# Will this change to a Trainium2 kernel pass its check?

The kernel runs 3 model parts in a row (electra, cnx2, lstm) on the 8 cores of one Trainium2 chip. It is written with Tile and Bass and kept as a source tree under src/, which a build step joins into one file. The check builds it, runs it in the instruction-level simulator with the race detector on, and compares the outputs with a reference. The source before the change passes.

## The change

~~~diff
--- a/src/cnx2/layer.py
+++ b/src/cnx2/layer.py
@@ -4,8 +4,8 @@
 def run(env, s, loads):
     h_mail, y_mail = ([Mail(env, f"c_{n}{h}") for h in range(2)] for n in "hy")
     z_mail = Mail(env, "c_z")
-    def load(n, mail):
-        env.stream.issue(s, [loads.pop(0) for _ in range(min(n, len(loads)))], gate=(mail.arrived, mail.arrived.n))
+    def load(mail):
+        env.stream.issue(s, loads.pop(0), gate=(mail.sent, mail.sent.n))
     s.meet(env.nc.scalar, env.nc.vector)
     for b in range(2):
         conv.norm(env, s, conv.conv(env, s, b, lambda k: k % 4 if b == 0 else k))
@@ -16,13 +16,13 @@
         prepare.fold_up(env, s, b)
         if b == 0:
             prepare.diagonals(env, s, 1, 0, 2)
-        load(2 if b == 0 else 5, h_mail[1])
+        load(h_mail[1])
         if b == 1:
             s.need(env.nc.gpsimd, "c_hall1")
             leave.share(env, s)
         ffn.up(env, s, b)
         response.share(env, s, b, z_mail)
-        load(2 if b == 0 else 4, z_mail)
+        load(z_mail)
         if b == 0:
             prepare.diagonals(env, s, 1, 2, 4)
         response.scale(env, s)
@@ -30,7 +30,8 @@
         if b == 0:
             prepare.diagonals(env, s, 1, 4, 7)
         finish.add(env, s, b == 1)
-        load(4 if b == 0 else 0, y_mail[1])
+        if b == 0:
+            load(y_mail[1])
     for h in range(2):
         s.need(env.nc.gpsimd, f"c_y1{h}")
         m = h_mail[h].send(env, env.arena["y1all"][:, h, :, :], env.arena["c_y1"][:, h, :], "repeat", "R p f -> S p R f")
--- a/src/electra/attend.py
+++ b/src/electra/attend.py
@@ -85,6 +85,7 @@
     b = mail.send(env, a["e_mixR"][:, :, WIN:KEEP], windows(mix[:], A_AT, A_ROWS, 8, A_ROWS), "rearrange", "R e S t -> S e R t")
     tables.warm(env, s, Act.Sqrt)
     s.note("e_mixR", (mail.arrived, b))
+    s.note("e_mix_sent", (mail.sent, mail.sent.n))
     mail.close(s, ["e_mixR"], ["e_mixT"])
     s.done(pe, pe.n, "e_qT", "e_kT", "e_v", "e_p", "e_pT")
     s.done(dve, dve.n, "e_max", "e_sum", "e_bv32", "e_mixT")
--- a/src/electra/layer.py
+++ b/src/electra/layer.py
@@ -1,22 +1,21 @@
 from src.cnx2 import prepare as cnx2
 from src.electra import attend, ffn, leave, loads, qkv, rows
 from src.lstm import prepare as lstm
-def run(env, s, behind_mix, by_act, by_pool):
+def run(env, s, behind_mix, by_pool):
     issue, groups = env.stream.issue, env.stream.issue_groups
     env.stream.hold(env.nc.sync, "e_wv")
     issue(s, loads.second(env))
     env.read_core_index("sp")
     qkv.run(env, s)
     attend.run(env, s)
-    issue(s, loads.third(env) + behind_mix(), gate=s.board["e_mixR"][0])
-    env.read_core_index("act")
+    issue(s, loads.w_down(env, 1) + behind_mix(), gate=s.board["e_mix_sent"][0])
     rows.between(env, s)
+    groups(s, env.nc.gpsimd, by_pool(0))
     marks = rows.mix_out(env, s)
     hid = ffn.up(env, s, marks)
-    groups(s, env.nc.scalar, by_act())
     cnx2.cols(env, s, 1, (2, 0))
     lstm.initial(env, s, (2, 1))
-    groups(s, env.nc.gpsimd, by_pool())
+    groups(s, env.nc.gpsimd, by_pool(1))
     cnx2.diagonals(env, s, 0, 3, 7)
     leave.turn(env, s, ffn.down(env, s, hid))
 
--- a/src/electra/loads.py
+++ b/src/electra/loads.py
@@ -19,13 +19,13 @@
     a, ins = env.arena, env.ins
     up = ins["electra_w_up"].rearrange("(k p) c -> p k c", p=128)
     return [Load("e_wo", a["e_wo"][:], ins["electra_w_o"].rearrange("(h e) d -> e h d", e=64)),
-            *[Load("e_wup", a["e_wup"][:, :, 512 * g:512 * g + 512], up[:, :, 512 * g:512 * g + 512]) for g in range(4)]]
+            *[Load("e_wup", a["e_wup"][:, :, 512 * g:512 * g + 512], up[:, :, 512 * g:512 * g + 512]) for g in range(4)], *w_down(env, 0)]
 def residual(env):
     x, res, pid = env.ins["electra_x"], env.arena["e_res"], env.pid["pool"]
     return [Load("e_res", res[0:WIN - HALO, :], x[bass.ds(pid * B_ROWS + 253, WIN - HALO), :]),
             Load("e_res", res[WIN - HALO:WIN, :], x[bass.ds((pid * B_ROWS + 304) % 640, HALO), :]),
             Load("e_res", res[WIN:KEEP, :], x[bass.ds(pid * A_ROWS, A_ROWS), :])]
-def third(env):
-    a, down = env.arena, env.ins["electra_w_down"].rearrange("(k p) c -> p k c", p=128)
-    return [Load("e_wdown", a["e_wdown"][:, :, 256 * h:256 * h + 256], down[:, :, 256 * h:256 * h + 256]) for h in range(2)]
+def w_down(env, half):
+    a, down, cols = env.arena, env.ins["electra_w_down"].rearrange("(k p) c -> p k c", p=128), slice(256 * half, 256 * half + 256)
+    return [Load("e_wdown", a["e_wdown"][:, :, cols], down[:, :, cols])]
 
--- a/src/lstm/layer.py
+++ b/src/lstm/layer.py
@@ -13,17 +13,15 @@
 TAIL = ["2.project", "2.share_x", "1.up2", "1.down", "2.stats", "x 1.share_parts", "2.turn", "2.up", "2.down",
         "2.share_parts", "1.total", "1.share_out", "2.total", "2.share_out"]
 SENDS = ("share_x", "share_parts", "share_out")
-LOADS = (3, 2, 2, 1, 1)
 def run(env, s, loads):
     mails = {n: Mail(env, f"l_{n}") for n in ("x", "p0", "p1", "o0", "o1", "o2")}
     posts, rec = [Post(env, s, g, mails["x"], mails[f"p{g % 2}"], mails[f"o{g}"]) for g in range(3)], Recurrence(env, s)
-    env.stream.issue(s, [loads.pop(0) for _ in range(6)], gate=s.board["y1all1"][0])
     tables.warm(env, s, Act.Sigmoid)
     rows.gather(env, s)
     for i in range(STEPS):
         step(env, s, rec, posts, i)
-        if i < len(LOADS):
-            env.stream.issue(s, [loads.pop(0) for _ in range(min(LOADS[i], len(loads)))], gate=(rec.mails[i % 2].arrived, rec.arrived[i + 1]))
+        if loads:
+            env.stream.issue(s, loads.pop(0), gate=(rec.mails[i % 2].sent, rec.mails[i % 2].sent.n))
         if i == 8:
             rec.mails[0].arrived.hold(env.nc.sync, rec.arrived[9])
     assert not loads
--- a/src/schedule.py
+++ b/src/schedule.py
@@ -25,9 +25,11 @@
     with section(env, "main") as s:
         start(env, s)
         thin = lambda queue, a, b: lloads.w_back(env, queue)[a:b]
-        electra.run(env, s, lambda: cloads.weights(env, 0) + cloads.weights(env, 1) + thin("sp", 0, 24) + lloads.initial(env),
-                    lambda: thin("act", 24, 30), lambda: thin("pool", 30, 48))
-        pauses = lloads.w_in(env) + lloads.mlp_small(env) + lloads.mlp(env)
+        electra.run(env, s, lambda: cloads.weights(env, 0)[0:1] + thin("sp", 0, 24) + lloads.initial(env),
+                    lambda i: thin("pool", *((24, 34), (34, 48))[i]))
+        w_in, mlp = lloads.w_in(env), lloads.mlp(env)
+        pauses = [cloads.weights(env, 0)[1:] + cloads.weights(env, 1)[0:1] + w_in[0:2], cloads.weights(env, 1)[1:] + w_in[2:4],
+                  w_in[4:8] + lloads.mlp_small(env) + mlp[0:6], mlp[6:12], mlp[12:17], mlp[17:18], mlp[18:19]]
         cnx2.run(env, s, pauses)
         posts = lstm.run(env, s, pauses)
         banks = [b[:] for b in env.arena.banks]
~~~

## Review

The diff moves the gates of weight loads from mail.arrived to mail.sent and moves part of w_back to the gpsimd queue. Where are Mail, sent, issue, issue_groups and the thin loads defined, and which lines in src/ wait on or increment sent?

~~~text
$ grep -rnE 'class Mail|\.sent\b|def issue|issue_groups|def w_back|read_core_index|e_wdown|class Stream|def hold|e_mix_sent|pid\[' src
src/electra/layer.py:5:    issue, groups = env.stream.issue, env.stream.issue_groups
src/electra/layer.py:8:    env.read_core_index("sp")
src/electra/layer.py:12:    env.read_core_index("act")
src/electra/plan.py:5:    ("e_wup", (128, 4, 2048), BF16), ("e_wdown", (128, 16, D), BF16),
src/electra/ffn.py:54:        env.stream.hold(nc.tensor, "e_wdown", first=half + 1)
src/electra/ffn.py:59:            mm = nc.tensor.matmul(ps, lhsT=a["e_hid"][:, k, :], rhs=a["e_wdown"][:, k, HALF * half:HALF * half + HALF], start=k == 0, stop=k == 15)
src/electra/ffn.py:67:    s.done(pe, pe.n, "e_hid", "e_wdown")
src/electra/loads.py:24:    x, res, pid = env.ins["electra_x"], env.arena["e_res"], env.pid["pool"]
src/electra/loads.py:30:    return [Load("e_wdown", a["e_wdown"][:, :, 256 * h:256 * h + 256], down[:, :, 256 * h:256 * h + 256]) for h in range(2)]
src/cnx2/ffn.py:49:        mail[0].sent.hold(e, mail[0].sent.n)
src/cnx2/ffn.py:50:        mail[1].sent.hold(e, mail[1].sent.n)
src/schedule.py:13:    nc, groups = env.nc, env.stream.issue_groups
src/schedule.py:19:    env.read_core_index("pool")
src/common/lines.py:9:    def hold(self, engine, mark):
src/common/stream.py:6:class Stream:
src/common/stream.py:10:    def issue(self, s, loads, gate=None):
src/common/stream.py:20:    def issue_groups(self, s, eng, *groups):
src/common/stream.py:30:    def hold(self, engine, *names, first=None):
src/common/constants.py:25:    m = s.pool(env.nc.gpsimd.tensor_copy(out=env.arena["edge"][:], in_=env.arena["edges"][:, bass.ds(env.pid["pool"], 2)]))
src/common/env.py:14:    def read_core_index(self, queue):
src/common/env.py:15:        self.pid[queue] = {"sp": self.nc.sync, "act": self.nc.scalar, "pool": self.nc.gpsimd}[queue].partition_id()
src/common/exchange.py:3:class Mail:
src/common/exchange.py:6:        self.sent = Line(env.tc, f"{name}_out", env.nc.gpsimd.remote_dma_broadcast_local_sem_inc)
src/common/exchange.py:7:        env.transfers += [self.arrived, self.sent]
src/common/exchange.py:9:        env.nc.gpsimd.remote_dma_broadcast_einops(dst, src, self.arrived.sem, self.sent.sem, sizes=sizes or None, **{kind: pattern})
src/common/exchange.py:11:        self.sent.n += self.sent.step
src/common/exchange.py:15:        s.done(self.sent, self.sent.n, *src)
src/lstm/recur.py:56:        mail.sent.hold(nc.vector, mail.sent.n)
src/lstm/post.py:27:        src = a["l_y1r"][:, g, bass.ds(self.env.pid["pool"] % 4 * UNITS, UNITS)]
src/lstm/post.py:65:        self.note("x_sent", mail.sent, mail.sent.n)
src/lstm/post.py:154:        self.note("p_sent", self.p_mail.sent, self.p_mail.sent.n)
src/lstm/post.py:155:        self.s.done(self.p_mail.sent, self.p_mail.sent.n, "l_psend")
src/lstm/post.py:175:        self.note("o_sent", self.o_mail.sent, self.o_mail.sent.n)
src/lstm/post.py:176:        self.s.done(self.o_mail.sent, self.o_mail.sent.n, "l_own")
src/lstm/loads.py:6:    a, ins, u0 = env.arena, env.ins, env.pid["pool"] * UNITS
src/lstm/loads.py:10:    a, b_in = env.arena, env.ins["lstm_b_in"].rearrange("(g u) -> g u", g=4)[:, bass.ds(env.pid["sp"] * UNITS, UNITS)]
src/lstm/loads.py:13:    src = env.ins["lstm_w_in"].rearrange("(k p) (g u) -> p k g u", p=128, g=4)[:, :, :, bass.ds(env.pid["sp"] * UNITS, UNITS)]
src/lstm/loads.py:15:def w_back(env, queue="sp"):
src/lstm/loads.py:16:    src = env.ins["lstm_w_back"].rearrange("(r s q) (g u) -> s g q r u", r=8, s=SLOTS, q=16, g=4)[:, :, :, :, bass.ds(env.pid[queue] * UNITS, UNITS)]
~~~

That grep printed Mail at src/common/exchange.py:3, Stream at src/common/stream.py:6 with issue at 10, issue_groups at 20 and hold at 30, and w_back at src/lstm/loads.py:15. How does issue place the gate and the tile waits, and does issue accept a list, on one queue?

~~~text
$ cat -n src/common/stream.py | sed -n '1,60p'
1	RING = 16
2	LOADED = 16
3	class Load:
4	    def __init__(self, name, dst, src):
5	        self.name, self.dst, self.src = name, dst, src
6	class Stream:
7	    def __init__(self, env):
8	        self.env, self.at, self.own, self.here = env, 0, 0, {}
9	        self.ring = [env.tc.alloc_semaphore(f"load{i}") for i in range(RING)]
10	    def issue(self, s, loads, gate=None):
11	        eng = self.env.nc.sync
12	        if gate and loads:
13	            gate[0].hold(eng, gate[1])
14	        for load in loads:
15	            slot, turn = self.at % RING, self.at // RING
16	            self.at += 1
17	            if turn:
18	                eng.wait_ge(self.ring[slot], LOADED * turn)
19	            self.start(s, eng, load, self.ring[slot], LOADED * (turn + 1))
20	    def issue_groups(self, s, eng, *groups):
21	        for group in groups:
22	            self.own += 1
23	            sem = self.env.tc.alloc_semaphore(f"own{self.own}")
24	            for load in group:
25	                self.start(s, eng, load, sem, LOADED * len(group))
26	    def start(self, s, eng, load, sem, count):
27	        eng.dma_start(out=load.dst, in_=load.src).then_inc(sem, LOADED)
28	        self.here.setdefault(load.name, []).append((sem, count))
29	        s.done_at.setdefault((sem, count), []).append(self.env.arena[load.name][:])
30	    def hold(self, engine, *names, first=None):
31	        for name in names:
32	            last = {sem.num: (sem, count) for sem, count in self.here[name][:first]}
33	            for sem, count in last.values():
34	                engine.wait_ge(sem, count)
~~~

The first grep placed the class Mail at src/common/exchange.py:3, with sent counted at line 11 and closed at line 15. When is arrived or sent advanced, is the counter cumulative, and what does close guard, so that a gate on sent means what?

~~~text
$ cat -n src/common/exchange.py | sed -n '1,40p'
1	from src.common.lines import Line
2	ARRIVED = 16
3	class Mail:
4	    def __init__(self, env, name):
5	        self.arrived = Line(env.tc, f"{name}_in", ARRIVED, fresh=True)
6	        self.sent = Line(env.tc, f"{name}_out", env.nc.gpsimd.remote_dma_broadcast_local_sem_inc)
7	        env.transfers += [self.arrived, self.sent]
8	    def send(self, env, dst, src, kind, pattern, **sizes):
9	        env.nc.gpsimd.remote_dma_broadcast_einops(dst, src, self.arrived.sem, self.sent.sem, sizes=sizes or None, **{kind: pattern})
10	        self.arrived.n += ARRIVED
11	        self.sent.n += self.sent.step
12	        return self.arrived.n
13	    def close(self, s, dst, src):
14	        s.done(self.arrived, self.arrived.n, *dst)
15	        s.done(self.sent, self.sent.n, *src)
16	def hello(env, s):
17	    a, mail = env.arena, Mail(env, "hello")
18	    s.need(env.nc.gpsimd, "half")
19	    mail.send(env, a["hello"][:].rearrange("p (r f) -> p r f", f=1), a["half"][0:1, 0:1], "repeat", "R p f -> S p R f")
20	    mail.close(s, ["hello"], ["half"])
~~~

Lines 10 to 19 of stream.py put loads on nc.sync behind the gate and ring waits, with no tile wait; exchange.py lines 10 to 11 count arrived and sent per send, and only arrived is fresh. Does Line.hold, which exchange.py line 1 imports, wait for a total that a later send could also meet?

~~~text
$ cat -n src/common/lines.py | sed -n '1,60p'
1	from contextlib import contextmanager
2	class Line:
3	    def __init__(self, tc, name, step=1, fresh=False):
4	        self.sem, self.step, self.n, self.name = tc.alloc_semaphore(name, fresh=fresh), step, 0, name
5	    def __call__(self, inst):
6	        inst.then_inc(self.sem, self.step)
7	        self.n += self.step
8	        return self.n
9	    def hold(self, engine, mark):
10	        engine.wait_ge(self.sem, mark)
11	class Section:
12	    def __init__(self, env, done):
13	        self.env, self.done_at, self.board, self.credit = env, done, {}, {}
14	        self.pe, self.act, self.dve, self.pool = env.lines
15	    def done(self, line, mark, *names):
16	        whole = [self.env.arena[n][:] if isinstance(n, str) else self.env.arena.pair_of(n) for n in names]
17	        self.done_at.setdefault((line.sem, mark), []).extend(whole)
18	    def close_lines(self):
19	        for line in (*self.env.lines, *self.env.transfers):
20	            if line.n:
21	                self.done_at.setdefault((line.sem, line.n), [])
22	    def note(self, name, *marks):
23	        self.board[name] = marks
24	    def need(self, engine, *names):
25	        for name in names:
26	            for line, mark in self.board[name]:
27	                line.hold(engine, mark)
28	    def meet(self, *engines):
29	        for engine in engines:
30	            for line in self.env.lines:
31	                line.hold(engine, line.n)
32	    def give(self, bank, line, mark):
33	        self.credit[bank] = (line, mark)
34	    def take(self, bank):
35	        if bank in self.credit:
36	            line, mark = self.credit.pop(bank)
37	            line.hold(self.env.nc.tensor, mark)
38	        return self.env.arena.banks[bank[0]][:, bank[1], :]
39	@contextmanager
40	def section(env, name):
41	    done = {}
42	    with env.tc.tile_critical(name=name, done=done):
43	        sec = Section(env, done)
44	        yield sec
45	        sec.close_lines()
~~~

lines.py line 10 shows hold as a bare wait_ge on a cumulative total, and line 42 opens one tile_critical. Recur.py line 56 waits on sent in nc.vector, and the diff gates on rec.mails[i % 2].sent.n after step i. In recur.py, which sends increment that semaphore, and what orders two of them?

~~~text
$ cat -n src/lstm/recur.py | sed -n '1,80p'
1	from concourse import mybir
2	from concourse.alu_op_type import AluOpType as Op
3	from src.common.arena import BF16
4	from src.common.exchange import Mail
5	from src.lstm.config import BATCH, CT, SLOTS, V, XK, weight_slot
6	Act = mybir.ActivationFunctionType
7	G = 4 * V
8	class Recurrence:
9	    def __init__(self, env, s):
10	        self.env, self.s, self.mails = env, s, [Mail(env, f"l_h{i}") for i in range(2)]
11	        self.arrived, self.updated = {}, {}
12	    def bank(self, i):
13	        return self.env.arena.banks[0][:, i % 2, 0:G]
14	    def gates(self, i, lhs, w, slots, start=False, stop=False):
15	        ps = self.bank(i)
16	        for c in slots:
17	            for j in range(CT):
18	                mm = self.env.nc.tensor.matmul(ps[BATCH * j:BATCH * j + BATCH, :].rearrange("p (g v) -> p g v", g=4), lhsT=lhs(c),
19	                                               rhs=w(c)[:, :, V * j:V * j + V], start=start and c == 0, stop=stop and c == slots[-1])
20	        return mm
21	    def bias(self, i):
22	        a = self.env.arena
23	        self.s.take((0, i % 2))
24	        return self.gates(i, lambda c: a["part"][:], lambda c: a["l_bin"][:], [0], start=True)
25	    def gates_x(self, i, slots, stop=False):
26	        a = self.env.arena
27	        return self.gates(i, lambda c: a["y1t"][:, c % XK, BATCH * i:BATCH * i + BATCH], lambda c: a["l_win"][:, c, :, :], slots, stop=stop)
28	    def gates_h(self, i, stop=True):
29	        a, nc = self.env.arena, self.env.nc
30	        if i in self.arrived:
31	            self.mails[(i - 1) % 2].arrived.hold(nc.tensor, self.arrived[i])
32	        mm = self.gates(i, lambda c: a["l_hT"][:, i, BATCH * c:BATCH * c + BATCH], lambda c: a["l_wback"][:, weight_slot(c), :, :], range(SLOTS), stop=stop)
33	        self.ready = self.s.pe(mm) if stop else None
34	    def cell(self, i):
35	        s, nc, a = self.s, self.env.nc, self.env.arena
36	        ps, gc, m2 = self.bank(i), a["l_gc"], a["l_m"]
37	        iff, o = a["l_if"][:, i % 2, :], a["l_o"][:, i % 2, :]
38	        s.pe.hold(nc.scalar, self.ready)
39	        s.act(nc.scalar.activation(gc[:, 0:V], ps[:, 2 * V:3 * V], Act.Tanh))
40	        m = s.act(nc.scalar.activation(iff, ps[:, 0:2 * V], Act.Sigmoid))
41	        s.act.hold(nc.vector, m)
42	        p = s.dve(nc.vector.tensor_tensor(out=m2[:], in0=iff, in1=gc[:], op=Op.mult))
43	        s.give((0, i % 2), s.act, s.act(nc.scalar.activation(o, ps[:, 3 * V:4 * V], Act.Sigmoid)))
44	        s.dve.hold(nc.vector, p)
45	        u = s.dve(nc.vector.tensor_tensor(out=gc[:, V:2 * V], in0=m2[:, 0:V], in1=m2[:, V:2 * V], op=Op.add))
46	        s.dve.hold(nc.scalar, u)
47	        t = s.act(nc.scalar.activation(a["l_tc"][:], gc[:, V:2 * V], Act.Tanh))
48	        s.act.hold(nc.vector, t)
49	        self.updated[i] = s.dve(nc.vector.tensor_tensor(out=a["l_h"][:], in0=o, in1=a["l_tc"][:], op=Op.mult))
50	    def share(self, i):
51	        env, s, nc, a = self.env, self.s, self.env.nc, self.env.arena
52	        pt, hs, mail = s.take((1, i % 2)).bitcast(BF16)[0:V, 0:128], a["l_hs"][:, i % 2, :], self.mails[i % 2]
53	        s.dve.hold(nc.tensor, self.updated[i])
54	        m = s.pe(nc.tensor.transpose(pt, a["l_h"][:], a["ident"][:]))
55	        s.pe.hold(nc.vector, m)
56	        mail.sent.hold(nc.vector, mail.sent.n)
57	        m = s.dve(nc.vector.tensor_copy(out=hs, in_=pt))
58	        s.give((1, i % 2), s.dve, m)
59	        s.dve.hold(nc.gpsimd, m)
60	        dst = a["l_hT"][:, i + 1, :].rearrange("p (k f) -> p k f", k=3)
61	        self.arrived[i + 1] = mail.send(env, dst, hs, "repeat", "R (k q) f -> S (q R) k f", k=3, q=16)
62	    def close(self):
63	        s = self.s
64	        s.done(s.pe, s.pe.n, "l_hT", "l_wback", "l_win", "y1t", "l_bin", "part", "l_h")
65	        s.done(s.act, s.act.n, "l_if", "l_o", "l_gc", "l_tc")
66	        s.done(s.dve, s.dve.n, "l_if", "l_o", "l_gc", "l_m", "l_tc", "l_h", "l_hs")
67	        for mail in self.mails:
68	            mail.close(s, ["l_hT"], ["l_hs"])
~~~

Recur.py lines 56 to 61 hold sent on nc.vector before the copy that nc.gpsimd waits for, so sends i and i+2 of one mail are ordered. Open hazards: loads with no tile wait landing on live bytes, weights used before their late load, and a queue that blocks. Which lines place, load and hold these tiles?

~~~text
$ grep -rnE 'stream\.hold\(|Load\(|def weights|def mlp|def w_in|def second|BF16\)|F32\)|after|share_with|over\(' src
src/electra/layer.py:6:    env.stream.hold(env.nc.sync, "e_wv")
src/electra/rows.py:13:    env.stream.hold(nc.gpsimd, "e_res", "e_vec")
src/electra/rows.py:35:    env.stream.hold(nc.tensor, "e_wo")
src/electra/plan.py:4:    ("e_wqk", (128, 4, 128), BF16), ("e_wv", (128, 4, 64), BF16), ("e_wo", (64, HEADS, D), BF16),
src/electra/plan.py:5:    ("e_wup", (128, 4, 2048), BF16), ("e_wdown", (128, 16, D), BF16),
src/electra/plan.py:6:    ("e_brow", (128, 2048), BF16),
src/electra/plan.py:9:    ("e_bqk", (128, 1), BF16), ("e_bqk32", (128, 1), F32), ("e_bv", (64, 1), BF16), ("e_bv32", (64, 1), F32),
src/electra/plan.py:10:    ("e_vec", (KEEP, 6, D), BF16),
src/electra/plan.py:11:    ("e_res", (KEEP, D), BF16), ("e_stage", (16, 128), BF16), ("col_a", (128, 16), F32),
src/electra/plan.py:14:    ("e_mixT", (64, 648), BF16), ("e_mixR", (64, HEADS, KEEP), BF16), ("e_x1", (KEEP, D), F32), ("e_bias", (KEEP, D), F32), ("e_mv", (KEEP, 8), F32),
src/electra/plan.py:17:    ("e_x", (128, 5, D), BF16), ("e_xT", (128, 4, 640), BF16), ("e_qT", (64, 640), BF16), ("e_kT", (64, 640), BF16),
src/electra/plan.py:18:    ("e_v", (128, 5, E), BF16), ("e_p", (128, 2, 640), BF16), ("e_pT", (128, 2, 5, 128), BF16), ("e_max", (128, 8), F32), ("e_sum", (128, 8), F32),
src/electra/plan.py:21:    ("e_t", (KEEP, D), F32), ("e_stats", (KEEP, 24), F32), ("e_nx", (KEEP, D), BF16),
src/electra/plan.py:22:    ("e_nT", (128, 4, KEEP), BF16), ("e_hid", (128, 16, KEEP), BF16),
src/electra/plan.py:24:KEPT = [("e_y0", (KEEP, D), BF16), ("e_y0all", (KEEP, HEADS, D), BF16)]
src/electra/ffn.py:30:    env.stream.hold(nc.tensor, "e_brow")
src/electra/ffn.py:34:        env.stream.hold(nc.tensor, "e_wup", first=g + 1)
src/electra/ffn.py:54:        env.stream.hold(nc.tensor, "e_wdown", first=half + 1)
src/electra/loads.py:8:    return [Load("e_x", a["e_x"][:, 0:2, :], x[:, 0:2, :]), Load("e_x", a["e_x"][:, 2:5, :], x[:, 2:5, :])], [
src/electra/loads.py:9:        Load("e_wqk", a["e_wqk"][:, :, 0:64], kp("q")), Load("e_wqk", a["e_wqk"][:, :, 64:128], kp("k")), Load("e_wv", a["e_wv"][:], kp("v")),
src/electra/loads.py:10:        *[Load("e_bqk", a["e_bqk"][64 * i:64 * i + 64, :], ins[f"electra_b_{n}"].unsqueeze(1)) for i, n in enumerate("qk")],
src/electra/loads.py:11:        Load("e_bv", a["e_bv"][:], ins["electra_b_v"].unsqueeze(1))]
src/electra/loads.py:16:    out = [Load("e_vec", a["e_vec"][:, i, :], ins[f"electra_{n}"].partition_broadcast(KEEP)) for i, n in enumerate(("b_o", "g_a", "b_a", "b_down", "g_m", "b_m"))]
src/electra/loads.py:17:    return out + [Load("e_brow", a["e_brow"][0:1, :], ins["electra_b_up"].unsqueeze(0))]
src/electra/loads.py:18:def second(env):
src/electra/loads.py:21:    return [Load("e_wo", a["e_wo"][:], ins["electra_w_o"].rearrange("(h e) d -> e h d", e=64)),
src/electra/loads.py:22:            *[Load("e_wup", a["e_wup"][:, :, 512 * g:512 * g + 512], up[:, :, 512 * g:512 * g + 512]) for g in range(4)]]
src/electra/loads.py:25:    return [Load("e_res", res[0:WIN - HALO, :], x[bass.ds(pid * B_ROWS + 253, WIN - HALO), :]),
src/electra/loads.py:26:            Load("e_res", res[WIN - HALO:WIN, :], x[bass.ds((pid * B_ROWS + 304) % 640, HALO), :]),
src/electra/loads.py:27:            Load("e_res", res[WIN:KEEP, :], x[bass.ds(pid * A_ROWS, A_ROWS), :])]
src/electra/loads.py:30:    return [Load("e_wdown", a["e_wdown"][:, :, 256 * h:256 * h + 256], down[:, :, 256 * h:256 * h + 256]) for h in range(2)]
src/electra/attend.py:44:            mm = nc.tensor.transpose(ps.bitcast(BF16)[:, 128 * k:128 * k + 128], p[:, 128 * k:128 * k + 128], ident[:])
src/electra/attend.py:49:        copied[n] = act(nc.scalar.activation(pt, ps.bitcast(BF16)[:, 0:640].rearrange("p (k c) -> p k c", k=TILES), Act.Copy))
src/cnx2/plan.py:3:WEIGHTS = [(f"c_{n}{b}", s, BF16) for b in range(2) for n, s in (
src/cnx2/plan.py:6:    ("stage", (COLS, 128), BF16), ("col", (128, COLS), F32), ("colb", (128, COLS), BF16), ("bup", (128, MT), F32), ("lsb", (128, KT), F32))]
src/cnx2/plan.py:7:SHARED = [("c_xb", (128, KT, WIN), BF16)]
src/cnx2/plan.py:9:    ("c_x", (128, KT, WIN), F32), ("c_u", (128, KT, OWN), BF16), ("c_sq", (128, KT, OWN), BF16), ("c_c", (128, KT, OWN), F32),
src/cnx2/plan.py:10:    ("c_mean", (128, OWN), F32), ("c_std", (128, OWN), F32), ("c_rstd", (128, OWN), F32),
src/cnx2/plan.py:11:    ("c_h0", (128, HK * OWN), BF16), ("c_h1", (128, HK * OWN), BF16), ("c_hid", (128, MT, POS), BF16), ("c_junk", (128, MT, POS), BF16),
src/cnx2/plan.py:12:    ("c_ssq", (128, 4), F32), ("c_size", (128, 3), F32), ("c_sizes", (128, 8, 3), F32), ("c_gs", (128, 4), F32), ("c_den", (128, 4), F32),
(92 lines in all)
~~~

That list printed weights in cnx2/plan.py line 3 as tiles per b, and stopped at 40 of 92 lines before the cnx2 and lstm loads and holds. In cnx2, which lines load each c_ weight, which hold it before a read, and which send or close each mail?

~~~text
$ grep -rnE 'stream|Load\(|def |send\(|sent|arrived|close\(|meet\(|need\(|\(f?"c_[a-z]+\{b\}|WEIGHTS|SHARED' src/cnx2
src/cnx2/layer.py:4:def run(env, s, loads):
src/cnx2/layer.py:7:    def load(n, mail):
src/cnx2/layer.py:8:        env.stream.issue(s, [loads.pop(0) for _ in range(min(n, len(loads)))], gate=(mail.arrived, mail.arrived.n))
src/cnx2/layer.py:9:    s.meet(env.nc.scalar, env.nc.vector)
src/cnx2/layer.py:21:            s.need(env.nc.gpsimd, "c_hall1")
src/cnx2/layer.py:35:        s.need(env.nc.gpsimd, f"c_y1{h}")
src/cnx2/layer.py:36:        m = h_mail[h].send(env, env.arena["y1all"][:, h, :, :], env.arena["c_y1"][:, h, :], "repeat", "R p f -> S p R f")
src/cnx2/layer.py:37:        s.note(f"y1all{h}", (h_mail[h].arrived, m))
src/cnx2/layer.py:38:        h_mail[h].close(s, [f"c_hall{h}", "y1all"], [f"c_h{h}", "c_y1"])
src/cnx2/layer.py:39:        y_mail[h].close(s, ["c_recv"], ["c_send"])
src/cnx2/layer.py:40:    z_mail.close(s, ["c_sizes"], ["c_ssq"])
src/cnx2/response.py:6:def share(env, s, b, mail):
src/cnx2/response.py:8:    s.need(nc.gpsimd, "c_ssq")
src/cnx2/response.py:9:    s.note("c_sizes", (mail.arrived, mail.send(env, a["c_sizes"][:], a["c_ssq"][:, 0:MT], "repeat", "R p f -> S p R f")))
src/cnx2/response.py:11:    s.need(nc.scalar, "c_ssq", "tiny")
src/cnx2/response.py:18:def scale(env, s):
src/cnx2/response.py:22:    s.need(nc.scalar, "c_sizes")
src/cnx2/response.py:32:    s.need(nc.vector, "c_gs", "c_hid")
src/cnx2/plan.py:3:WEIGHTS = [(f"c_{n}{b}", s, BF16) for b in range(2) for n, s in (
src/cnx2/plan.py:7:SHARED = [("c_xb", (128, KT, WIN), BF16)]
src/cnx2/conv.py:8:def conv(env, s, b, source):
src/cnx2/conv.py:10:    s.need(nc.tensor, "c_xb", f"c_diag{b}")
src/cnx2/conv.py:20:def norm(env, s, conved):
src/cnx2/conv.py:63:def share(env, s, mails):
src/cnx2/conv.py:65:        s.need(env.nc.gpsimd, f"c_h{h}")
src/cnx2/conv.py:66:        m = mails[h].send(env, env.arena[f"c_hall{h}"][:], env.arena[f"c_h{h}"][:], "repeat", "R p f -> S p R f")
src/cnx2/conv.py:67:        s.note(f"c_hall{h}", (mails[h].arrived, m))
src/cnx2/finish.py:5:def enter(env, s):
src/cnx2/finish.py:7:    s.need(nc.gpsimd, "c_xb")
src/cnx2/finish.py:10:def residual(env, s, b):
src/cnx2/finish.py:12:    s.need(nc.gpsimd, "c_x", f"c_lsb{b}")
src/cnx2/finish.py:18:def add(env, s, last):
src/cnx2/finish.py:20:    s.need(nc.vector, "c_x'")
src/cnx2/finish.py:24:        s.need(nc.tensor, f"c_recv{h}")
src/cnx2/ffn.py:8:def up(env, s, b):
src/cnx2/ffn.py:10:    s.need(nc.tensor, f"c_wup{b}", "ones", "zeros")
src/cnx2/ffn.py:15:    def part(m, h):
src/cnx2/ffn.py:21:    s.need(nc.tensor, "c_hall0")
src/cnx2/ffn.py:24:    s.need(nc.tensor, "c_hall1")
src/cnx2/ffn.py:39:def down(env, s, b, mail):
(60 lines in all)
~~~

Those lines show one z_mail sent from response.py line 9 for both b, with nc.gpsimd needing c_ssq at line 8, and no hold of z_mail.sent printed in src/cnx2. In response.py, what orders the second z send after the end of the first, so that the diff's nc.sync wait on z_mail.sent has one meaning?

~~~text
$ cat -n src/cnx2/response.py | sed -n '1,45p'
1	from concourse import mybir
2	from concourse.alu_op_type import AluOpType as Op
3	from src.cnx2.config import COL, GRN_EPS, MT
4	from src.common import tables
5	Act = mybir.ActivationFunctionType
6	def share(env, s, b, mail):
7	    nc, a = env.nc, env.arena
8	    s.need(nc.gpsimd, "c_ssq")
9	    s.note("c_sizes", (mail.arrived, mail.send(env, a["c_sizes"][:], a["c_ssq"][:, 0:MT], "repeat", "R p f -> S p R f")))
10	    tables.warm(env, s, Act.Sqrt)
11	    s.need(nc.scalar, "c_ssq", "tiny")
12	    m = s.act(nc.scalar.activation(a["c_size"][:], a["c_ssq"][:, 0:MT], Act.Sqrt, bias=a["tiny"][:]))
13	    s.act.hold(nc.gpsimd, m)
14	    gs = s.pool(nc.gpsimd.tensor_tensor(out=a["c_gs"][:, 0:MT], in0=a["c_size"][:], in1=a[f"c_col{b}"][:, COL["grn"]:COL["grn"] + MT], op=Op.mult))
15	    s.note("c_gs", (s.pool, gs))
16	    s.done(s.act, m, "c_size", "c_ssq", "tiny")
17	    s.done(s.pool, gs, "c_gs", "c_size", f"c_col{b}")
18	def scale(env, s):
19	    nc, a, pe, act, dve = env.nc, env.arena, s.pe, s.act, s.dve
20	    bank, den, sc, hid = s.take((3, 1)), a["c_den"], a["c_scale"], a["c_hid"]
21	    dve.hold(nc.tensor, dve.n)
22	    s.need(nc.scalar, "c_sizes")
23	    m = act(nc.scalar.activation(a["c_sizes"][:], a["c_sizes"][:], Act.Sqrt, bias=a["tiny"][:]))
24	    act.hold(nc.tensor, m)
25	    m = pe(nc.tensor.matmul(bank[:, 0:24], lhsT=a["mean32"][:], rhs=a["c_sizes"][:].rearrange("p r m -> p (r m)"), start=True, stop=True))
26	    pe.hold(nc.vector, m)
27	    m = dve(nc.vector.tensor_scalar(out=a["c_junk2"][:], in0=bank[:, 0:24], scalar1=1.0, scalar2=GRN_EPS, op0=Op.mult, op1=Op.add, accum_out=den[:, 0:1]))
28	    s.give((3, 1), dve, m)
29	    dve.hold(nc.vector, m)
30	    m = dve(nc.vector.reciprocal(den[:, 1:2], den[:, 0:1]))
31	    dve.hold(nc.vector, m)
32	    s.need(nc.vector, "c_gs", "c_hid")
33	    m = dve(nc.vector.tensor_scalar(out=sc[:, 0:MT], in0=a["c_gs"][:, 0:MT], scalar1=den[:, 1:2], scalar2=1.0, op0=Op.mult, op1=Op.add))
34	    dve.hold(nc.vector, m)
35	    dve.hold(nc.scalar, m)
36	    s.note("c_hid_0", (dve, dve(nc.vector.tensor_scalar_mul(hid[:, 0, :], hid[:, 0, :], sc[:, 0:1]))))
37	    s.note("c_hid_1", (act, act(nc.scalar.activation(hid[:, 1, :], hid[:, 1, :], Act.Copy, scale=sc[:, 1:2]))))
38	    s.note("c_hid_2", (dve, dve(nc.vector.tensor_scalar_mul(hid[:, 2, :], hid[:, 2, :], sc[:, 2:3]))))
39	    s.done(pe, pe.n, "c_sizes", "mean32")
40	    s.done(act, act.n, "c_hid", "c_scale", "c_sizes")
41	    s.done(dve, dve.n, "c_hid", "c_junk2", "c_den", "c_gs", "c_scale")
~~~

Response.py lines 8 to 9 show no hold of z_mail.sent before the second send, so the wait of the diff after b=0 may be reachable by both sends. The library's checks decide this: which lines of lib/concourse report a semaphore race, and on which rule for a local send semaphore?

~~~text
$ grep -rnE '[Ss]emaphore race|SemaphoreRace|semaphore_race|sem_race|race.{0,40}sem|sem.{0,40}race|local_sem.{0,60}(race|order|inc)|fresh' lib/concourse
(library or docs, not printed)
~~~

The grep pointed at race_detector.pyi line 42 for SemaphoreRace without giving its rule. Which pages of docs/ state when a semaphore wait is a race, and how the local count of a remote broadcast is ordered against a later broadcast that counts on the same semaphore?

~~~text
$ grep -rnE 'SemaphoreRace|[Ss]emaphore race|local_sem|sent semaphore|different increments|same semaphore|happens.before|out of order' docs
(library or docs, not printed)
~~~

The docs grep pointed to 02-tile.md line 319, but to no rule for two such sends. The earlier grep pointed to race_detector.pyi line 42. What does that stub say makes a semaphore wait a race?

~~~text
$ cat -n lib/concourse/race_detector.pyi | sed -n '1,80p'
(library or docs, not printed)
~~~

The stub names SemaphoreRace but gives no rule. The b=1 z send follows the nc.sync wait if what feeds c_ssq needs a load behind that wait. Which lines load or need c_w tiles, write c_ssq, and name the plans (KEPT, SHARED, WEIGHTS) that place the tiles?

~~~text
$ grep -rnE 'Load\(f?"(c|l|m)_|Load\(n|c_w[a-z]+|"c_ssq"|KEPT|SHARED|WEIGHTS|plan\.[A-Z]|tile_pool|def weights|cloads\.' src
src/electra/plan.py:3:WEIGHTS = [
src/electra/plan.py:24:KEPT = [("e_y0", (KEEP, D), BF16), ("e_y0all", (KEEP, HEADS, D), BF16)]
src/cnx2/layer.py:40:    z_mail.close(s, ["c_sizes"], ["c_ssq"])
src/cnx2/response.py:8:    s.need(nc.gpsimd, "c_ssq")
src/cnx2/response.py:9:    s.note("c_sizes", (mail.arrived, mail.send(env, a["c_sizes"][:], a["c_ssq"][:, 0:MT], "repeat", "R p f -> S p R f")))
src/cnx2/response.py:11:    s.need(nc.scalar, "c_ssq", "tiny")
src/cnx2/response.py:12:    m = s.act(nc.scalar.activation(a["c_size"][:], a["c_ssq"][:, 0:MT], Act.Sqrt, bias=a["tiny"][:]))
src/cnx2/response.py:16:    s.done(s.act, m, "c_size", "c_ssq", "tiny")
src/cnx2/plan.py:3:WEIGHTS = [(f"c_{n}{b}", s, BF16) for b in range(2) for n, s in (
src/cnx2/plan.py:7:SHARED = [("c_xb", (128, KT, WIN), BF16)]
src/cnx2/plan.py:12:    ("c_ssq", (128, 4), F32), ("c_size", (128, 3), F32), ("c_sizes", (128, 8, 3), F32), ("c_gs", (128, 4), F32), ("c_den", (128, 4), F32),
src/cnx2/plan.py:17:KEPT = [("c_y1", (128, 2, HK * OWN), BF16), ("y1all", (128, 2, 8, HK * OWN), BF16), ("y1t", (128, KT, POS), BF16)]
src/cnx2/ffn.py:10:    s.need(nc.tensor, f"c_wup{b}", "ones", "zeros")
src/cnx2/ffn.py:18:            mm = nc.tensor.matmul(ps[m].rearrange("p (r t) -> p r t", t=OWN), lhsT=a[f"c_wup{b}"][:, k, 128 * m:128 * m + 128],
src/cnx2/ffn.py:33:        q = dve(nc.vector.scalar_tensor_tensor(out=a["c_junk"][:, m, :], in0=a["c_hid"][:, m, :], scalar=1.0, in1=a["c_hid"][:, m, :], op0=Op.mult, op1=Op.mult, accum_out=a["c_ssq"][:, m:m + 1]))
src/cnx2/ffn.py:34:    s.note("c_ssq", (dve, q))
src/cnx2/ffn.py:36:    s.done(pe, pe.n, "c_hall0", "c_hall1", f"c_wup{b}")
src/cnx2/ffn.py:38:    s.done(dve, dve.n, "c_junk", "c_ssq")
src/cnx2/ffn.py:42:    w, evac, ls = a[f"c_wdown{b}"], [], a[f"c_col{b}"][:, COL["ls"]:COL["ls"] + KT]
src/cnx2/ffn.py:43:    env.stream.hold(nc.tensor, f"c_wdown{b}")
src/cnx2/ffn.py:70:    s.done(pe, pe.n, f"c_wdown{b}", "c_hid")
src/cnx2/prepare.py:19:    nc, a, col, w = env.nc, env.arena, env.arena[f"c_col{b}"], env.arena[f"c_wup{b}"]
src/cnx2/prepare.py:20:    env.stream.hold(nc.tensor, f"c_wup{b}")
src/cnx2/prepare.py:24:    s.note(f"c_wup{b}", (s.dve, m))
src/cnx2/prepare.py:26:    s.done(s.dve, m, f"c_wup{b}", f"c_bup{b}", f"c_col{b}")
src/cnx2/loads.py:7:def weights(env, b):
src/cnx2/loads.py:9:    return [Load(f"c_wup{b}", a[f"c_wup{b}"][:], ins[f"cnx2_w_up{b}"].rearrange("(k p) c -> p k c", p=128)),
src/cnx2/loads.py:10:            Load(f"c_wdown{b}", a[f"c_wdown{b}"][:], ins[f"cnx2_w_down{b}"].rearrange("(m p) c -> p m c", p=128))]
src/schedule.py:21:           cloads.small(env, 0), cloads.small(env, 1), lloads.state(env))
src/schedule.py:28:        electra.run(env, s, lambda: cloads.weights(env, 0) + cloads.weights(env, 1) + thin("sp", 0, 24) + lloads.initial(env),
src/common/map.py:7:    small = a.stack(0, constants.PLAN + cnx2.CONSTS + cnx2.SHARED + lstm.CONSTS)
src/common/map.py:8:    weights = a.stack(small, electra.WEIGHTS)
src/common/map.py:10:    kept = a.stack(weights, electra.KEPT + cnx2.MAIL + cnx2.KEPT)
src/common/map.py:14:    cweights = a.stack(work, cnx2.WEIGHTS)
src/lstm/loads.py:7:    return [Load("l_h0", a["l_h0"][:], ins["lstm_h0"]),
src/lstm/loads.py:8:            *[Load("l_c0", a["l_c0"][BATCH * j:BATCH * j + BATCH, :], ins["lstm_c0"][:, bass.ds(u0 + V * j, V)]) for j in range(CT)]]
src/lstm/loads.py:11:    return [Load("l_bin", a["l_bin"][:], b_in.partition_broadcast(128))]
src/lstm/loads.py:14:    return [Load("l_win", env.arena["l_win"][:, 6 * h:6 * h + 6, g, :], src[:, 6 * h:6 * h + 6, g, :]) for g in range(4) for h in range(2)]
src/lstm/loads.py:17:    return [Load("l_wback", env.arena["l_wback"][:, s, g, :], src[s, g]) for s in range(SLOTS) for g in range(4)]
src/lstm/loads.py:21:    out += [Load("l_bo", a["l_bo"][:], ins["lstm_b_o"].partition_broadcast(128)), Load("l_bmd", a["l_bmd"][:], ins["lstm_b_mdown"].partition_broadcast(128))]
(43 lines in all)
~~~

The last result showed weights is [c_wup, c_wdown] (cnx2/loads.py lines 9 to 10) and that of these two ffn.up needs c_wup1, so nothing read puts the second z send behind the nc.sync wait; map.py stacks were named but their overlaps not read. Does the run report a semaphore race on the sent counters?

## Verdict

1. The change gates nc.sync loads on Mail.sent, which counts on this core, where they were gated on Mail.arrived; it also reorders loads.
2. Line.hold is a bare wait_ge on a running total (lines.py 9-10). Such a wait is likely clean if each earlier send has ended before the next one counts.
3. recur.py 56-61: nc.vector holds l_h sent before the copy that nc.gpsimd waits for, so sends i and i+2 are ordered. This is closed. The grep shows ffn.py 49-50 holding sent inside cnx2; likely that covers y_mail.
4. z_mail: response.py 8-9 needs c_ssq, then sends, and the grep for .sent showed no hold of z_mail.sent. The b=1 send follows ffn.up, which needs c_wup1 (ffn.py 10). That load sits in the first pause, ahead of the z wait; c_wdown1, behind it, is held only in down.
5. h_mail[1], b=0: down holds c_wdown0 (ffn.py 43), loaded behind the wait, so the next h send likely follows it. For b=1, y1all's send (layer.py 36) uses the same mail, and no read line puts it behind the wait.
6. Arrivals are likely chained through other cores; the diff's load holds the local count of z_mail on nc.sync, but no printed line holds it on nc.gpsimd ahead of the second send. Two sends can likely meet one wait: this risk weighs most. The detector's rule was not shown.
7. Open: overlaps in map.py for e_wdown, l_wback, mlp and l_win, and the gpsimd order in electra.

Forecast: semaphore race.

## The check

~~~text
tile_stack_electra_cnx2_lstm.py: 41 modules, 1538 lines
E   concourse.bass_interp.WorkerRaceCondition: Worker process crashed during simulation: 1 (exit code 1), 2 (exit code 1), 3 (exit code 1), 4 (exit code 1), 5 (exit code 1), 6 (exit code 1), 7 (exit code 1), 8 (exit code 1)
E   Worker 1 raised bass_rust.SemaphoreRace: Pool (I-1483) increments semaphore 145 from 16 to 32 and is not ordered after SP (I-1169)'s wait for it >= 16, which can be met by Pool (I-1160) (incremented it to 16) and also by this update: on hardware the wait may pass after either.
E   (The other workers' errors are in this exception's `raised`, and on stderr.)
1 failed
~~~

## Finding the cause

The run raised SemaphoreRace on semaphore 145: Pool I-1483 and Pool I-1160 can both meet the wait of SP I-1169 for 16. That agrees with two sends of one mail, and does not name the mail. Which lines of check.log name semaphore 145, or report other semaphores on other workers?

~~~text
$ grep -rnE 'SemaphoreRace|I-1483|I-1160|I-1169|c_z_out|c_h[01]_out|semaphore 145' check.log
29:bass_rust.SemaphoreRace: Pool (I-1483) increments semaphore 145 from 16 to 32 and is not ordered after SP (I-1169)'s wait for it >= 16, which can be met by Pool (I-1160) (incremented it to 16) and also by this update: on hardware the wait may pass after either.
43:bass_rust.SemaphoreRace: Pool (I-1483) increments semaphore 145 from 16 to 32 and is not ordered after SP (I-1169)'s wait for it >= 16, which can be met by Pool (I-1160) (incremented it to 16) and also by this update: on hardware the wait may pass after either.
57:bass_rust.SemaphoreRace: Pool (I-1483) increments semaphore 145 from 16 to 32 and is not ordered after SP (I-1169)'s wait for it >= 16, which can be met by Pool (I-1160) (incremented it to 16) and also by this update: on hardware the wait may pass after either.
71:bass_rust.SemaphoreRace: Pool (I-1483) increments semaphore 145 from 16 to 32 and is not ordered after SP (I-1169)'s wait for it >= 16, which can be met by Pool (I-1160) (incremented it to 16) and also by this update: on hardware the wait may pass after either.
85:bass_rust.SemaphoreRace: Pool (I-1483) increments semaphore 145 from 16 to 32 and is not ordered after SP (I-1169)'s wait for it >= 16, which can be met by Pool (I-1160) (incremented it to 16) and also by this update: on hardware the wait may pass after either.
99:bass_rust.SemaphoreRace: Pool (I-1483) increments semaphore 145 from 16 to 32 and is not ordered after SP (I-1169)'s wait for it >= 16, which can be met by Pool (I-1160) (incremented it to 16) and also by this update: on hardware the wait may pass after either.
113:bass_rust.SemaphoreRace: Pool (I-1483) increments semaphore 145 from 16 to 32 and is not ordered after SP (I-1169)'s wait for it >= 16, which can be met by Pool (I-1160) (incremented it to 16) and also by this update: on hardware the wait may pass after either.
127:bass_rust.SemaphoreRace: Pool (I-1483) increments semaphore 145 from 16 to 32 and is not ordered after SP (I-1169)'s wait for it >= 16, which can be met by Pool (I-1160) (incremented it to 16) and also by this update: on hardware the wait may pass after either.
142:E   Worker 1 raised bass_rust.SemaphoreRace: Pool (I-1483) increments semaphore 145 from 16 to 32 and is not ordered after SP (I-1169)'s wait for it >= 16, which can be met by Pool (I-1160) (incremented it to 16) and also by this update: on hardware the wait may pass after either.
~~~

The log gives the same report at lines 29, 43 and later, on one semaphore and the same three instructions, without naming the mail. Do the lines above line 29 carry a traceback or a source line that says which send is I-1483 and which wait is I-1169?

~~~text
$ cat -n check.log | sed -n '1,46p'
1	INFO:   [tile-sched] seeded slot tags at schedule_block entry: 0
2	INFO: coresim phase load the stock activation tables: 0.47s wall, 0.47s cpu in this process
3	INFO: coresim shared blob: 0.06GiB/core x 8 cores = 0.45GiB (poisoned at alloc) less 0.34GiB of inputs used in place; top mems: lstm_w_in=0.02GiB, lstm_w_back=0.02GiB, electra_w_up=0.00GiB, electra_w_down=0.00GiB, timed_kernel/l_hT_150=0.00GiB, timed_kernel/l_precv_220=0.00GiB, out_2=0.00GiB, lstm_w_mup=0.00GiB; the run needs 0.1GiB (extra 0.0GiB), 0.1GiB fits
4	INFO: coresim phase allocate and poison shared mems (80 mems): 0.02s wall, 0.11s cpu in this process
5	INFO: forking 8 workers one after another
6	Worker: 1, cores: [0]
7	Worker: 2, cores: [1]
8	Worker: 3, cores: [2]
9	Worker: 4, cores: [3]
10	Worker: 5, cores: [4]
11	Worker: 6, cores: [5]
12	Worker: 7, cores: [6]
13	Worker: 8, cores: [7]
14	INFO: coresim phase fork 8 workers: 0.12s wall, 0.11s cpu in this process
15	INFO: coresim phase copy 0.0 GB of inputs into 8 cores (0.4 GB used in place): 0.01s wall, 0.02s cpu in this process
16	Worker 4 failed:
29	bass_rust.SemaphoreRace: Pool (I-1483) increments semaphore 145 from 16 to 32 and is not ordered after SP (I-1169)'s wait for it >= 16, which can be met by Pool (I-1160) (incremented it to 16) and also by this update: on hardware the wait may pass after either.
30	Worker 8 failed:
43	bass_rust.SemaphoreRace: Pool (I-1483) increments semaphore 145 from 16 to 32 and is not ordered after SP (I-1169)'s wait for it >= 16, which can be met by Pool (I-1160) (incremented it to 16) and also by this update: on hardware the wait may pass after either.
44	Worker 2 failed:
~~~

The traceback at lines 16 to 29 names no line of src/, so the mail stays unnamed; I-1160 and I-1169 are nine numbers apart. In the changed src/cnx2/layer.py, which code lies between each send and its load call, so that the gap tells z_mail from h_mail[1]?

~~~text
$ cat -n src/cnx2/layer.py | sed -n '1,42p'
1	from src.cnx2 import conv, ffn, finish, prepare, response
2	from src.common.exchange import Mail
3	from src.electra import leave
4	def run(env, s, loads):
5	    h_mail, y_mail = ([Mail(env, f"c_{n}{h}") for h in range(2)] for n in "hy")
6	    z_mail = Mail(env, "c_z")
7	    def load(mail):
8	        env.stream.issue(s, loads.pop(0), gate=(mail.sent, mail.sent.n))
9	    s.meet(env.nc.scalar, env.nc.vector)
10	    for b in range(2):
11	        conv.norm(env, s, conv.conv(env, s, b, lambda k: k % 4 if b == 0 else k))
12	        conv.share(env, s, h_mail)
13	        if b == 0:
14	            finish.enter(env, s)
15	        finish.residual(env, s, b)
16	        prepare.fold_up(env, s, b)
17	        if b == 0:
18	            prepare.diagonals(env, s, 1, 0, 2)
19	        load(h_mail[1])
20	        if b == 1:
21	            s.need(env.nc.gpsimd, "c_hall1")
22	            leave.share(env, s)
23	        ffn.up(env, s, b)
24	        response.share(env, s, b, z_mail)
25	        load(z_mail)
26	        if b == 0:
27	            prepare.diagonals(env, s, 1, 2, 4)
28	        response.scale(env, s)
29	        ffn.down(env, s, b, y_mail)
30	        if b == 0:
31	            prepare.diagonals(env, s, 1, 4, 7)
32	        finish.add(env, s, b == 1)
33	        if b == 0:
34	            load(y_mail[1])
35	    for h in range(2):
36	        s.need(env.nc.gpsimd, f"c_y1{h}")
37	        m = h_mail[h].send(env, env.arena["y1all"][:, h, :, :], env.arena["c_y1"][:, h, :], "repeat", "R p f -> S p R f")
38	        s.note(f"y1all{h}", (h_mail[h].arrived, m))
39	        h_mail[h].close(s, [f"c_hall{h}", "y1all"], [f"c_h{h}", "c_y1"])
40	        y_mail[h].close(s, ["c_recv"], ["c_send"])
41	    z_mail.close(s, ["c_sizes"], ["c_ssq"])
~~~

Layer.py has response.share at line 24 and load(z_mail) at line 25 together, while lines 13 to 18 sit between the h sends and line 19, so semaphore 145 is likely z_mail. Line 37 sends on h_mail again after the b=1 gate. Does ffn.py hold y_mail.sent before each y send?

~~~text
$ cat -n src/cnx2/ffn.py | sed -n '24,75p'
24	    s.need(nc.tensor, "c_hall1")
25	    marks = [pe(part(0, 1)), pe(part(1, 1))]
26	    part(2, 0)
27	    marks.append(pe(part(2, 1)))
28	    for m in range(MT):
29	        pe.hold(nc.scalar, marks[m])
30	        g = act(nc.scalar.activation(a["c_hid"][:, m, :], ps[m], Act.Gelu_apprx_tanh, bias=a[f"c_bup{b}"][:, m:m + 1]))
31	        s.give(UP[m], act, g)
32	        act.hold(nc.vector, g)
33	        q = dve(nc.vector.scalar_tensor_tensor(out=a["c_junk"][:, m, :], in0=a["c_hid"][:, m, :], scalar=1.0, in1=a["c_hid"][:, m, :], op0=Op.mult, op1=Op.mult, accum_out=a["c_ssq"][:, m:m + 1]))
34	    s.note("c_ssq", (dve, q))
35	    s.note("c_hid", (act, g))
36	    s.done(pe, pe.n, "c_hall0", "c_hall1", f"c_wup{b}")
37	    s.done(act, g, f"c_bup{b}")
38	    s.done(dve, dve.n, "c_junk", "c_ssq")
39	def down(env, s, b, mail):
40	    nc, a, pe, act, dve = env.nc, env.arena, s.pe, s.act, s.dve
41	    ps = [s.take((k // 2, k % 2)) for k in range(KT)]
42	    w, evac, ls = a[f"c_wdown{b}"], [], a[f"c_col{b}"][:, COL["ls"]:COL["ls"] + KT]
43	    env.stream.hold(nc.tensor, f"c_wdown{b}")
44	    s.need(nc.tensor, "c_hid_0")
45	    for k in range(KT):
46	        nc.tensor.matmul(ps[k][:, PAD:PAD + POS], lhsT=w[:, 0, 128 * k:128 * k + 128], rhs=a["c_hid"][:, 0, :], start=True, stop=False)
47	    s.need(nc.tensor, "c_hid_1", "c_hid_2")
48	    for e in (nc.scalar, nc.vector):
49	        mail[0].sent.hold(e, mail[0].sent.n)
50	        mail[1].sent.hold(e, mail[1].sent.n)
51	    for k in range(KT):
52	        for m in (1, 2):
53	            mm = nc.tensor.matmul(ps[k][:, PAD:PAD + POS], lhsT=w[:, m, 128 * k:128 * k + 128], rhs=a["c_hid"][:, m, :], start=False, stop=m == 2)
54	        mark = pe(mm)
55	        src = windows(ps[k], 0, OWN, 8, WIN)
56	        dst = a["c_send"][:, k // HK, :, :].rearrange("p s (k t) -> p s k t", k=HK)[:, :, k % HK, :]
57	        if k % 2 == 0:
58	            pe.hold(nc.scalar, mark)
59	            evac.append((act, act(nc.scalar.activation(dst, src, Act.Copy, scale=ls[:, k:k + 1]))))
60	        else:
61	            pe.hold(nc.vector, mark)
62	            evac.append((dve, dve(nc.vector.tensor_scalar_mul(dst, src, ls[:, k:k + 1]))))
63	        s.give((k // 2, k % 2), *evac[k])
64	        if k % HK == HK - 1:
65	            h = k // HK
66	            for line, m in evac[-2:]:
67	                line.hold(nc.gpsimd, m)
68	            arrived = mail[h].send(env, a["c_recv"][:, h, :, :], a["c_send"][:, h, :, :].rearrange("p s f -> p (s f)"), "rearrange", "R p (S f) -> S p R f")
69	            s.note(f"c_recv{h}", (mail[h].arrived, arrived))
70	    s.done(pe, pe.n, f"c_wdown{b}", "c_hid")
71	    s.done(act, act.n, "c_send", f"c_col{b}")
72	    s.done(dve, dve.n, "c_send", f"c_col{b}")
~~~

Ffn.py lines 48 to 50 and 66 to 68 show y_mail.sent held on nc.scalar and nc.vector before the copies that nc.gpsimd waits for, so y sends are ordered; z and h have no like hold. Earlier map.py printed stacks: where do the earlier loaded mlp, l_win and l_wback lie?

~~~text
$ cat -n src/common/map.py | sed -n '1,40p'
1	from src.cnx2 import plan as cnx2
2	from src.common import constants
3	from src.common.arena import TOTAL
4	from src.electra import plan as electra
5	from src.lstm import plan as lstm
6	def place(a):
7	    small = a.stack(0, constants.PLAN + cnx2.CONSTS + cnx2.SHARED + lstm.CONSTS)
8	    weights = a.stack(small, electra.WEIGHTS)
9	    assert a.stack(small, lstm.MLP + lstm.POST_ROWS) <= weights
10	    kept = a.stack(weights, electra.KEPT + cnx2.MAIL + cnx2.KEPT)
11	    state = a.stack(kept, lstm.STATE)
12	    bridge = a.stack(state, electra.CONSTS + electra.BRIDGE)
13	    work = max(a.stack(bridge, electra.FRONT), a.stack(bridge, electra.BACK), a.stack(state, cnx2.WORK))
14	    cweights = a.stack(work, cnx2.WEIGHTS)
15	    assert a.stack(work, lstm.POST) <= cweights
16	    end = a.stack(cweights, lstm.RECUR + lstm.STORED)
17	    assert end <= TOTAL
~~~

Map.py lines 8 to 16 put lstm.MLP on the electra.WEIGHTS bytes, and l_wback's and l_win's plans were not printed. The y_mail gate in layer.py line 34 follows electra.run in program order; the report is on a semaphore, so the sends are the cause to cure. Does the kernel pass once nc.gpsimd holds sent before the two unordered sends?

The message names SP I-1169 waiting for semaphore 145 >= 16, met by Pool I-1160 and also by the update of Pool I-1483. It is likely z_mail.sent: layer.py line 24 sends and line 25 gates at once, and the two numbers are nine apart. The b=0 send counts to 16; the b=1 send at response.py line 9 counts to 32, with no hold of sent ahead of it, and nothing it needs lies behind the wait: c_wup1 is in the first pause. The change set this off by gating load on mail.sent at layer.py line 8. The y1all send at line 37 likely leaves h_mail[1] the same after the b=1 gate, while ffn.py lines 48 to 50 and recur.py line 56 hold sent first.

~~~diff
--- a/src/cnx2/layer.py
+++ b/src/cnx2/layer.py
@@ -34,6 +34,7 @@
             load(y_mail[1])
     for h in range(2):
         s.need(env.nc.gpsimd, f"c_y1{h}")
+        h_mail[h].sent.hold(env.nc.gpsimd, h_mail[h].sent.n)
         m = h_mail[h].send(env, env.arena["y1all"][:, h, :, :], env.arena["c_y1"][:, h, :], "repeat", "R p f -> S p R f")
         s.note(f"y1all{h}", (h_mail[h].arrived, m))
         h_mail[h].close(s, [f"c_hall{h}", "y1all"], [f"c_h{h}", "c_y1"])
--- a/src/cnx2/response.py
+++ b/src/cnx2/response.py
@@ -6,6 +6,7 @@
 def share(env, s, b, mail):
     nc, a = env.nc, env.arena
     s.need(nc.gpsimd, "c_ssq")
+    mail.sent.hold(nc.gpsimd, mail.sent.n)
     s.note("c_sizes", (mail.arrived, mail.send(env, a["c_sizes"][:], a["c_ssq"][:, 0:MT], "repeat", "R p f -> S p R f")))
     tables.warm(env, s, Act.Sqrt)
     s.need(nc.scalar, "c_ssq", "tiny")
~~~

The semaphore race on 145 should be gone, as nc.gpsimd sees the first send end before it starts the second. The kernel likely passes; a remaining risk is that the detector wants the second send after the nc.sync wait itself.

~~~text
tile_stack_electra_cnx2_lstm.py: 41 modules, 1540 lines
Relative error of output 0 in the simulator: 4.167e-03
Relative error of output 1 in the simulator: 5.171e-03
Relative error of output 2 in the simulator: 6.084e-03
1 passed
~~~

The fix was run again with one part left out at a time (lines of the changed kernel):
- src/cnx2/layer.py:37: needed; without it: E   concourse.bass_interp.WorkerRaceCondition: Worker process crashed during simulation: 1 (exit code 1), 2 (exit code 1), 3 (exit code 1), 4 (exit code 1), 5 (exit code 1), 6 (exit code 1), 7 (exit c
- src/cnx2/response.py:9: needed; without it: E   concourse.bass_interp.WorkerRaceCondition: Worker process crashed during simulation: 1 (exit code 1), 2 (exit code 1), 3 (exit code 1), 4 (exit code 1), 5 (exit code 1), 6 (exit code 1), 7 (exit c

## Why

In the changed src/cnx2/layer.py, load makes nc.sync wait on mail.sent, a running total. At b=0 one such wait is on z_mail.sent; at b=1 response.py sent on z_mail again with no hold of that count on nc.gpsimd. The run raised SemaphoreRace: Pool I-1483 was not ordered after SP I-1169's wait for semaphore 145 >= 16, which I-1160 and I-1483 could both meet. The output names no mail; z_mail is inferred. With holds of sent on nc.gpsimd before the z_mail and y1all sends, the check passed. Leaving out either hold brought WorkerRaceCondition back, its details cut off, so the y1all race is inferred too. In these runs, with nc.sync waiting on mail.sent, both holds on nc.gpsimd together passed, and either one alone failed.

Read before the verdict: src/common/stream.py:1-60, src/common/exchange.py:1-40, src/common/lines.py:1-60, src/lstm/recur.py:1-80, src/cnx2/response.py:1-45, lib/concourse/race_detector.pyi:1-80.
